# Will this change to a Trainium2 kernel pass its check?

The kernel runs 3 model parts in a row (mamba780, stable3, mt5d) on the 8 cores of one Trainium2 chip. It is written with Tile and Bass and kept as a source tree under src/, which a build step joins into one file. The check builds it, runs it in the instruction-level simulator with the race detector on, and compares the outputs with a reference. The source before the change passes.

## The change

~~~diff
--- a/src/schedule.py
+++ b/src/schedule.py
@@ -21,10 +21,12 @@
     m = mamba_plan.Weights(core)
     m_out = mamba_out.Output(core, m)
     s = stable_plan.Weights(core)
-    for i in range(3):
-        s.load(i)
     kt = stable_keys.Transposer(core)
-    for i in range(6):
+    s.load(0)
+    kt.load(0)
+    s.load(1)
+    s.load(2)
+    for i in range(1, 6):
         kt.load(i)
     s.load_small(core)
     t_gains = mt5_plan.Gains(core)
@@ -35,18 +37,18 @@
     m_out.send(*mamba.front(core, m, early))
     folded.begin()
     folded.tile(0)
+    kt.pump(CHUNK)
     y0 = m_out.finish()
     folded.tile(1)
     folded.tile(2)
     folded.rows()
-    kt.pump(CHUNK)
     folded.scale_singles()
-    kt.pump(2, "a")
+    t_gains = t_gains.columns(core)
+    tab = tables.Tables(core, s)
+    kt.pump(3, "a")
     cached = stable_plan.Values(core)
     xn = norm.normalized(core, s, y0)
-    kt.pump(3, "a")
-    t_gains = t_gains.columns(core)
-    tab = tables.Tables(core, s)
+    kt.pump(2, "a")
     h = norm.transposed(core, s, xn)
     new_token = qkv.Turned(core, s, qkv.project(h, folded))
     turned = new_token.queries()
~~~

## Review

The change moves key loads, kt.pump calls, t_gains.columns and tables.Tables within src/schedule.py. What does src/schedule.py contain around these calls, and in which order do they stand?

~~~text
$ cat -n src/schedule.py | sed -n '1,80p'
1	from src.common.consts import Consts
2	from src.common.warm import Warmer
3	from src.handover import Handover
4	from src.mamba780 import layer as mamba
5	from src.mamba780 import outproj as mamba_out
6	from src.mamba780 import plan as mamba_plan
7	from src.mt5d import layer as mt5
8	from src.mt5d import memory as mt5_memory
9	from src.mt5d import norm as mt5_norm
10	from src.mt5d import plan as mt5_plan
11	from src.mt5d import selfattn as mt5_self
12	from src.mt5d.blocks import PAIRS, SLOTS, Heads
13	from src.stable3 import fold, norm, oproj, qkv, scores, softmax, tables, values
14	from src.stable3 import keys as stable_keys
15	from src.stable3 import plan as stable_plan
16	CHUNK = 5
17	def run(core):
18	    nc, stream = core.nc, core.stream
19	    nc.scalar.preload_act_table_set(Consts.LN_EXP)
20	    core.consts = Consts(core)
21	    m = mamba_plan.Weights(core)
22	    m_out = mamba_out.Output(core, m)
23	    s = stable_plan.Weights(core)
24	    for i in range(3):
25	        s.load(i)
26	    kt = stable_keys.Transposer(core)
27	    for i in range(6):
28	        kt.load(i)
29	    s.load_small(core)
30	    t_gains = mt5_plan.Gains(core)
31	    folded = fold.Fold(core, s)
32	    def early():
33	        s.small_vectors(core)
34	        folded.diagonals(m.acts)
35	    m_out.send(*mamba.front(core, m, early))
36	    folded.begin()
37	    folded.tile(0)
38	    y0 = m_out.finish()
39	    folded.tile(1)
40	    folded.tile(2)
41	    folded.rows()
42	    kt.pump(CHUNK)
43	    folded.scale_singles()
44	    kt.pump(2, "a")
45	    cached = stable_plan.Values(core)
46	    xn = norm.normalized(core, s, y0)
47	    kt.pump(3, "a")
48	    t_gains = t_gains.columns(core)
49	    tab = tables.Tables(core, s)
50	    h = norm.transposed(core, s, xn)
51	    new_token = qkv.Turned(core, s, qkv.project(h, folded))
52	    turned = new_token.queries()
53	    kt.pump(2, "av")
54	    new_token.keys_and_values()
55	    spread = scores.spread_queries(core, s, tab, turned, kt)
56	    out = stable_plan.Output(core)
57	    own = new_token.own_scores()
58	    sc, sm = scores.CacheScores(core, s, kt, spread), softmax.Softmax(core, s)
59	    mix = values.Mix(core, s, tab, sm.p)
60	    sc.chunk(CHUNK)
61	    sc.chunk(CHUNK)
62	    sm.row_parts(0, sc.out)
63	    sc.chunk(CHUNK)
64	    cached.load_last()
65	    out.load("near")
66	    sm.row_maximum(0, own, 2)
67	    sc.chunk()
68	    sm.exponents(0, sc.out, 3)
69	    sm.row_parts(1, sc.out)
70	    sc.chunk()
71	    sm.row_maximum(1, own, 2)
72	    sc.chunk()
73	    sm.exponents(1, sc.out, 3)
74	    sm.row_parts(2, sc.out)
75	    mix.group_total(0)
76	    mix.chunk(0, cached)
77	    sm.row_maximum(2, own, 2)
78	    mix.chunk(1, cached)
79	    handover = Handover(core, s)
80	    sm.exponents(2, sc.out, 3)
~~~

Those lines showed the order: three s.load calls, six kt.load calls, then pumps of 5, 2, 3 and 2 between the other phases. How does the Transposer's pump in src/stable3/keys.py allocate tiles and choose engines?

~~~text
$ cat -n src/stable3/keys.py | sed -n '1,80p'
1	from src.common.transpose import transpose
2	from src.common.types import BF, P
3	from src.stable3 import config as c
4	from src.stable3 import plan
5	PER_BANK = 8
6	CHUNK_BLOCKS = plan.CHUNK // 2 * c.BLOCKS
7	UNITS = c.PAIRS * c.BLOCKS // PER_BANK
8	PER_CHUNK = CHUNK_BLOCKS // PER_BANK
9	class Transposer:
10	    BEFORE, BESIDE = (0, 1, 6, 7), (0, 1, 4, 7)
11	    def __init__(self, core):
12	        self.core, self.keys = core, plan.Keys(core)
13	        self.done, self.chunks = 0, []
14	        self.load = self.keys.load
15	    def block(self, pair, k):
16	        i = pair * c.BLOCKS + k
17	        assert i < self.done * PER_BANK, "this block has not been transposed"
18	        return self.chunks[i // CHUNK_BLOCKS][:, i % CHUNK_BLOCKS, :]
19	    def pump(self, units, engines="vavav", banks=BEFORE):
20	        for n in range(min(units, UNITS - self.done)):
21	            self._step(self.done, engines[n % len(engines)], banks[self.done % len(banks)])
22	            self.done += 1
23	    def _bank(self, b):
24	        return self.core.arena.bank(b, [P, PER_BANK, P], BF, name=f"s_kt{self.done}bank{b}")
25	    def _step(self, unit, engine, bank):
26	        ps = self._bank(bank)
27	        self._fill(unit)(ps)
28	        self._empty(unit)(self.core.nc.scalar if engine == "a" else self.core.nc.vector, ps)
29	    def _fill(self, unit):
30	        chunk, at = divmod(unit * PER_BANK, CHUNK_BLOCKS)
31	        if at == 0:
32	            self.chunks.append(self.keys.transposed_chunk(chunk))
33	        flat = self.keys.raw[chunk][:].rearrange("p b f -> p (b f)")
34	        def fill(ps):
35	            for j in range(PER_BANK):
36	                last = transpose(self.core, ps[:, j, :], flat[:, (at + j) * P : (at + j + 1) * P])
37	            return last
38	        return fill
39	    def _empty(self, unit):
40	        chunk, at = divmod(unit * PER_BANK, CHUNK_BLOCKS)
41	        dst = self.chunks[chunk][:, at : at + PER_BANK, :]
42	        scalar = self.core.nc.scalar
43	        return lambda engine, ps: (engine.copy if engine is scalar else engine.tensor_copy)(dst, ps[:])
~~~

By default, pump in keys.py places unit n in bank BEFORE[n mod 4], from (0, 1, 6, 7), through core.arena.bank. Which other places in src/ take banks, and where is arena.bank defined?

~~~text
$ grep -rnE '\.bank\(|def bank|banks=|class Arena' src
src/stable3/norm.py:28:        ps = core.arena.bank(bank, [P, blocks, P], BF, name=f"s_xt{bank}")
src/stable3/values.py:13:        self.total = core.arena.bank(5, [P, c.HEADS, c.B], name="s_lps")
src/stable3/values.py:31:        self.sums = core.arena.bank(0, [P, c.PAIRS, 2, c.HEADS], name="s_ops")
src/stable3/values.py:38:        ps = core.arena.bank((4, 7, 2)[i % 3], [P, PAIRS_A_CHUNK, parts, c.HEADS], name=f"s_pvps{i}")
src/stable3/tables.py:23:        ps = core.arena.bank(1, [P, c.BLOCKS, c.E], BF, name="s_tableps")
src/stable3/fold.py:41:        ps = self.core.arena.bank(PAIRS[self.turn % 2], [P, 2, 512], name=f"s_foldps{k}")
src/stable3/scores.py:10:        kt.pump(1, banks=kt.BEFORE)
src/stable3/scores.py:11:        ps = core.arena.bank(3 - k % 2, [P, c.PAIRS, 2, c.HEADS], name=f"s_qsps{k}")
src/stable3/scores.py:30:            self.ps = self.core.arena.bank(5 + bank, [P, PAIRS_A_BANK, c.COMBOS, c.HEADS], name=f"s_sps{bank}")
src/stable3/softmax.py:21:        ps = self.core.arena.bank(bank, [c.B, c.HEADS, c.SHI], name=f"s_maxps{g}")
src/stable3/softmax.py:29:        ps = core.arena.bank(bank, [P, GROUP], BF, name=f"s_maxrow{g}")
src/stable3/qkv.py:33:        ps = core.arena.bank(2, [c.E, c.HEADS, c.B], BF, name="s_qtps")
src/stable3/oproj.py:11:    ps = core.arena.bank(5, [P, c.NEAR], name="s_nearps")
src/stable3/oproj.py:24:            self.ps = self.core.arena.bank(0, [P, c.FAR], name="s_farps")
src/stable3/keys.py:19:    def pump(self, units, engines="vavav", banks=BEFORE):
src/stable3/keys.py:24:        return self.core.arena.bank(b, [P, PER_BANK, P], BF, name=f"s_kt{self.done}bank{b}")
src/mamba780/mix.py:7:    ps = core.arena.bank(6, [P, c.T], name="m_linkps")
src/mamba780/mix.py:14:    ps = core.arena.bank(2, [P, c.VB, P], BF, name="m_valps")
src/mamba780/mix.py:31:    ps = core.arena.bank(3, [P, c.VB, c.T], name="m_mixps")
src/mamba780/mix.py:50:    total = core.arena.bank(2, [P, 1], name="m_sqps")
src/mamba780/inproj.py:10:        ps = a.bank(bank, [P, count, c.T], BF, name=f"m_xt{bank}")
src/mamba780/inproj.py:23:    ps = a.bank(6, [P, c.T], F32, name="m_rps")
src/mamba780/inproj.py:31:        self.ps = core.arena.bank(bank, [P, blocks, c.T], F32, name=name)
src/mamba780/decay.py:8:    ps = core.arena.bank(6, [P, c.HEADS], F32, name="m_dtps")
src/mamba780/decay.py:23:    ps = a.bank(6, [P, c.HEADS], F32, name="m_runps")
src/mamba780/decay.py:29:        ps = a.bank(bank, [P, len(heads), c.T], F32, name=f"m_runb{bank}")
src/mamba780/vectors.py:23:        ps = core.arena.bank(7, [P, c.HEADS, c.KD], BF, name="m_wdtps")
src/mamba780/conv.py:20:    ps = core.arena.bank(bank, [P, len(blocks), c.T], name=f"m_conv{bank}")
src/mamba780/outproj.py:20:            ps = core.arena.bank(4 + b, [P, PER_BANK], name=f"m_yps{b}")
src/mamba780/outproj.py:35:        ps = core.arena.bank(1, [P, c.COLS], name="m_ysum")
src/common/warm.py:6:        self.out = core.arena.bank(bank, [P, COLS], F32, name="warm_" + name)
src/common/arena.py:33:class Arena:
src/common/arena.py:46:    def bank(self, first, shape, dtype=F32, name=None):
src/common/vectors.py:7:    ps = core.arena.bank(bank, [P, n + n % 2], BF, name=name)
src/common/vectors.py:11:    ps = core.arena.bank(bank, [partitions, row.shape[1]], name=name)
src/mt5d/selfattn.py:21:    ps = core.arena.bank(4, [c.T, 3, c.COLS], name="t_qkvps")
src/mt5d/selfattn.py:28:    banks = [core.arena.bank(5 + i, [P, c.KD, c.T], BF, name=f"t_qktps{i}") for i in range(2)]
src/mt5d/norm.py:16:    raw = core.arena.bank(2, [P, c.KD, c.T], BF, name="t_xtps")
src/mt5d/norm.py:20:    scaled = core.arena.bank(3, [P, c.KD, c.T], BF, name="t_xnps")
src/mt5d/norm.py:31:    ps = core.arena.bank(bank, [P, c.MINE], name=name + "ps")
(51 lines in all)
~~~

The bank list names s_foldps as a shared candidate. How does src/common/arena.py track overlap and release between tiles at one place?

~~~text
$ cat -n src/common/arena.py | sed -n '1,80p'
1	from src.common.types import BF, BYTES, F32
2	BANK = 2048
3	SBUF_PLAN = {
4	    "kt": (0, 71_680),
5	    "vc": (71_680, 51_200),
6	    "vlast": (61_440, 10_240),
7	    "l1": (71_680, 51_200),
8	    "wqkv": (122_880, 38_496),
9	    "so": (122_880, 20_480),
10	    "l2b": (143_360, 17_920),
11	    "mw": (161_376, 33_952),
12	    "l2": (161_376, 33_952),
13	    "keep": (195_328, 17_248),
14	    "tw": (0, 61_440),
15	    "tm": (71_680, 51_200),
16	    "l3": (161_376, 33_952),
17	}
18	def size_of(shape, dtype):
19	    need = BYTES[dtype]
20	    for n in shape[1:]:
21	        need *= n
22	    return -(-need // 32) * 32
23	class Region:
24	    def __init__(self, arena, name):
25	        self.arena, self.name = arena, name
26	        self.at, self.size = SBUF_PLAN[name]
27	        self.end = self.at + self.size
28	    def tile(self, shape, dtype=BF, name=None):
29	        need = size_of(shape, dtype)
30	        assert self.at + need <= self.end, f"region {self.name} is full at {name}: {need} > {self.end - self.at}"
31	        offset, self.at = self.at, self.at + need
32	        return self.arena.place(offset, shape, dtype, name)
33	class Arena:
34	    def __init__(self, sbuf, psum):
35	        self.sbuf, self.psum = sbuf, psum
36	        self.places = {}
37	    def region(self, name):
38	        return Region(self, name)
39	    def place(self, offset, shape, dtype, name):
40	        self.places[name] = (offset, size_of(shape, dtype))
41	        return self.sbuf.tile(list(shape), dtype, offset=offset, name=name)
42	    def over(self, old, shape, dtype=BF, name=None):
43	        at, size = self.places[old]
44	        assert size_of(shape, dtype) <= size, f"{name} does not fit over {old}"
45	        return self.place(at, shape, dtype, name)
46	    def bank(self, first, shape, dtype=F32, name=None):
47	        return self.psum.tile(list(shape), dtype, offset=first * BANK, name=name)
~~~

Fold phases surround the moved pump and use bank PAIRS for s_foldps. Which banks, engines and tiles do begin, tile, rows and scale_singles in src/stable3/fold.py touch?

~~~text
$ cat -n src/stable3/fold.py | sed -n '1,80p'
1	from src.common.matmul import BankGroup
2	from src.common.types import ALU, BF, P
3	from src.stable3 import config as c
4	HALF = 3 * c.COLS // 2
5	BLOCK = 120
6	BLOCKS = 2 * HALF // BLOCK
7	PAIRS = (2, 6)
8	class Fold:
9	    def __init__(self, core, w):
10	        self.core, self.w, self.turn = core, w, 0
11	    def diagonals(self, spare):
12	        self.diag = spare.tile([P, c.KD, P], BF, name="s_gaindiag")
13	        gains = self.w.gains[:, 0, :].unsqueeze(2).to_broadcast([P, c.KD, P])
14	        self.core.nc.gpsimd.affine_select(
15	            out=self.diag[:], in_=gains, pattern=[[0, c.KD], [-1, P]], compare_op=ALU.is_equal, fill=0.0, base=0, channel_multiplier=1
16	        )
17	        self.parts = spare.tile([P, 2, BLOCKS], BF, name="s_biasparts")
18	    def begin(self):
19	        nc, bank = self.core.nc, self.core.arena.bank
20	        self.ps, self.columns = bank(4, [P, 2, 512], name="s_qkvps"), bank(0, [P, BLOCKS], name="s_biasps")
21	        self.halves = [BankGroup(nc, BLOCKS + c.KX) for _ in range(2)]
22	        self.bias = BankGroup(nc, c.KD * BLOCKS)
23	    def add(self, half, lhsT, k):
24	        self.halves[half](self.ps[:, half, :HALF], lhsT, self.w.columns(k, half * HALF, (half + 1) * HALF))
25	    def tile(self, i):
26	        for k in self.w.blocks_of(i):
27	            if k >= c.KX:
28	                continue
29	            twins = [k, k + c.KX] if k + c.KX < c.KD else [k]
30	            for j in twins:
31	                for m in range(BLOCKS):
32	                    self.bias(self.columns[:, m : m + 1], self.w.columns(j, m * BLOCK, m * BLOCK + P), self.w.gains[:, 1, j : j + 1])
33	            if len(twins) == 2:
34	                self._scale(k, twins)
35	    def scale_singles(self):
36	        for k in range(c.KD - c.KX, c.KX):
37	            own = self.w.columns(k, 0, 2 * HALF)
38	            self.core.nc.vector.tensor_scalar(own, own, self.w.gains32[:, 0, k : k + 1], None, op0=ALU.mult)
39	    def _scale(self, k, twins):
40	        nc, own = self.core.nc, self.w.columns(k, 0, 2 * HALF)
41	        ps = self.core.arena.bank(PAIRS[self.turn % 2], [P, 2, 512], name=f"s_foldps{k}")
42	        for half in range(2):
43	            for n, j in enumerate(twins):
44	                cols = self.w.columns(j, half * HALF, (half + 1) * HALF)
45	                nc.tensor.matmul(ps[:, half, :HALF], lhsT=self.diag[:, j, :], rhs=cols, start=n == 0, stop=n == 1)
46	        (nc.vector.tensor_copy if self.turn % 2 else nc.scalar.copy)(own.rearrange("p (i f) -> p i f", i=2), ps[:, :, :HALF])
47	        self.turn += 1
48	    def rows(self):
49	        nc, parts, ident = self.core.nc, self.parts, self.core.consts.ident
50	        nc.vector.tensor_copy(parts[:, 0, :], self.columns[:])
51	        nc.vector.scalar_tensor_tensor(parts[:, 1, :], parts[:, 0, :], -1.0, self.columns[:], op0=ALU.mult, op1=ALU.add)
52	        for m in range(BLOCKS):
53	            half, first = divmod(m * BLOCK, HALF)
54	            for i in range(2):
55	                column = parts[:BLOCK, i, m : m + 1].to_broadcast([BLOCK, P])
56	                self.halves[half](self.ps[:, half, first : first + BLOCK], column, ident[:BLOCK, :BLOCK])
~~~

fold.py line 20 opens s_biasps in bank 0 at begin, and rows reads it on lines 50-51; the moved pump opens s_kt0bank0 in bank 0 between. Nothing in arena.py guards that, as it passes an offset to psum.tile, so the pool decides what an overlap means. Where do the pools of src/ get created?

~~~text
$ grep -rnE 'tile_pool|TileContext|release|add_dep|priority|Arena\(|alloc_' src
src/main.py:33:        core = Core(tc, ins, outs, Arena(sbuf, psum))
src/common/stream.py:25:        self.sems = [core.tc.alloc_semaphore(f"stream{i}") for i in range(DEPTH)]
~~~

The grep shows Arena(sbuf, psum) at src/main.py line 33. Which pools does src/main.py open over SBUF and PSUM, with which options?

~~~text
$ cat -n src/main.py | sed -n '1,60p'
1	from src import schedule
2	from src.common.arena import Arena
3	from src.common.core import Core
4	from src.common.stream import Stream
5	ALL = ("core_a", "core_b", "hbm")
6	def input_shard_spec():
7	    cols = (None, ALL)
8	    return {
9	        "mamba780_w_z": cols,
10	        "mamba780_w_dt": cols,
11	        "mamba780_dt_bias": (ALL,),
12	        "mamba780_a_log": (ALL,),
13	        "mamba780_skip": (ALL,),
14	        "mamba780_g_o": (ALL,),
15	        "mamba780_w_o": (ALL, None),
16	        "stable3_w_q": cols,
17	        "stable3_w_k": cols,
18	        "stable3_w_v": cols,
19	        "stable3_k_past": (None, ALL, None, None),
20	        "stable3_v_past": (None, ALL, None, None),
21	        "mt5d_w_q": cols,
22	        "mt5d_w_ck": cols,
23	        "mt5d_w_cv": cols,
24	        "mt5d_w_k": cols,
25	        "mt5d_w_v": cols,
26	        "mt5d_w_gate": cols,
27	        "mt5d_w_up": cols,
28	        "mt5d_w_down": cols,
29	    }
30	def tile_stack_mamba780_stable3_mt5d_kernel(tc, ins, outs):
31	    nc = tc.nc
32	    with tc.sbuf_pool(name="arena", bufs=1) as sbuf, tc.psum_pool(name="banks", bufs=1) as psum:
33	        core = Core(tc, ins, outs, Arena(sbuf, psum))
34	        core.stream = Stream(core)
35	        with tc.manual_schedule():
36	            schedule.run(core)
~~~

main.py opens both pools with bufs=1 and manual_schedule. The pool decides what a bank reopened at an explicit offset means for s_biasps. Which pages in docs/ speak of pools, offsets, slots and release?

~~~text
$ grep -rnE 'offset=|overlap.*(tile|pool|slot)|(releas|evict).*(tile|slot)|stale' docs
(library or docs, not printed)
~~~

The docs grep pointed to docs/trainium-docs/programming-models/02-tile.md lines 48-65 on tiles placed by offset. What does that page say about a tile used after another took its bytes?

~~~text
$ cat -n docs/trainium-docs/programming-models/02-tile.md | sed -n '44,70p'
(library or docs, not printed)
~~~

The page says that a tile's first write waits for the last use of tiles written earlier on its bytes, so s_kt0bank0 would wait for s_biasps. The same page holds further lines on manual scheduling and tile releases. Which lines of docs/trainium-docs/programming-models/02-tile.md speak of manual_schedule and cycles?

~~~text
$ grep -rnE 'manual_schedule|tile_critical|cycle of|deadlock|done=' docs/trainium-docs/programming-models/02-tile.md
(library or docs, not printed)
~~~

The grep pointed to lines 140-195 of 02-tile.md. What do they say on manual order?

~~~text
$ cat -n docs/trainium-docs/programming-models/02-tile.md | sed -n '138,200p'
(library or docs, not printed)
~~~

By 02-tile.md line 184, inside a manual_schedule region without engines=, as in main.py line 35, every engine issues in written order. The hazards include bank 0 between s_biasps and s_kt0bank0, and bank 6 of unit 2. Hazard one also needs the engine of the transposes that fill s_kt0bank0. Which engine does transpose in src/common/transpose.py use, and does it open any tile of its own?

~~~text
$ cat -n src/common/transpose.py | sed -n '1,40p'
1	def transpose(core, out, in_):
2	    n = in_.shape[0]
3	    ident = core.consts.ident if out.dtype == core.consts.ident[:].dtype else core.consts.ident32
4	    return core.nc.tensor.transpose(out, in_, ident[:n, :n])
5	def transpose_blocks(core, out, src, blocks):
6	    width = out.shape[0]
7	    for i, j in enumerate(blocks):
8	        transpose(core, out[:, i, :], src[:, j * width : (j + 1) * width])
~~~

transpose is on PE, and the fold lines showed s_biasps read in rows. Does the check meet the wait cycle on bank 0?

## Verdict

1. The change moves kt.pump(CHUNK) from behind folded.rows() to directly behind folded.tile(0); it also reorders loads, tables and gains.
2. fold.py line 20 puts s_biasps in bank 0. Line 32 writes it on PE in tile(0), and again in tile(1) and tile(2). Lines 50-51 read it in rows.
3. keys.py line 10 puts unit 0 in bank 0; transpose.py line 4 fills it on PE. Before the change, rows stood ahead of that fill, so its wait for the last use of s_biasps could be met.
4. 02-tile.md line 48 makes a first write wait for the last use of earlier tiles on its bytes. Now that last use, in rows, needs the bias matmuls of tile(1) and tile(2), which stand behind the fill on PE. main.py line 35 and 02-tile.md line 184 fix that order. The fill waits for rows, and rows waits for matmuls behind the fill: a cycle.
5. Bank 6: s_foldps (fold.py lines 41-46) is opened, filled and emptied without another pump between, so it adds waits, likely no cycle.

Forecast: deadlock.

## The check

~~~text
tile_stack_mamba780_stable3_mt5d.py: 45 modules, 1716 lines
E   concourse.bass_interp.DeadlockException: Deadlock detected!
E   Tile s_v0_1035 (needed by I-2937, InstRemoteWaitInc from src/common/stream.py:37) is waiting for a slot of tag 'offset=71680 bytes=10240 bufs=1 align_bytes=32' of pool 'arena' (bufs=1); live tiles on the bytes of that tag's free slots: m_every_199, m_x_128.
E   Tile s_kt0bank0_766 (needed by I-768, InstMatmult from src/common/transpose.py:4) is waiting for a slot of tag 'offset=0 bytes=2048 bufs=1 align_bytes=32' of pool 'banks' (bufs=1); all of that tag's slots are held by s_biasps_677.
E   If the tiles on a line above must be live at the same time, raise bufs= for their tag or give some of them another tag.
E   If tiles on the same bytes must be live at the same time, give one of them other bytes, for example with offset= or a larger ring window.
Core 0 deadlocked waiting for tile slot s_v0_1035 (space=SB, bytes=1310720, tag=Some("offset=71680 bytes=10240 bufs=1 align_bytes=32_arena_95")) in I-2937
Core 0 deadlocked waiting for tile slot s_kt0bank0_766 (space=PSUM, bytes=262144, tag=Some("offset=0 bytes=2048 bufs=1 align_bytes=32_banks_98")) in I-768
(cores stuck: [0]; every core's waits and its program are in check.log)
1 failed
~~~

## Finding the cause

The message confirmed that s_kt0bank0 waits for the slot held by s_biasps, and that s_v0 waits for m_every and m_x. Tables' tiles now come first in l2, under which l3 lies. Does src/schedule.py write l3 tiles while tab is still used?

~~~text
$ cat -n src/schedule.py | sed -n '28,107p'
28	    s.load(2)
29	    for i in range(1, 6):
30	        kt.load(i)
31	    s.load_small(core)
32	    t_gains = mt5_plan.Gains(core)
33	    folded = fold.Fold(core, s)
34	    def early():
35	        s.small_vectors(core)
36	        folded.diagonals(m.acts)
37	    m_out.send(*mamba.front(core, m, early))
38	    folded.begin()
39	    folded.tile(0)
40	    kt.pump(CHUNK)
41	    y0 = m_out.finish()
42	    folded.tile(1)
43	    folded.tile(2)
44	    folded.rows()
45	    folded.scale_singles()
46	    t_gains = t_gains.columns(core)
47	    tab = tables.Tables(core, s)
48	    kt.pump(3, "a")
49	    cached = stable_plan.Values(core)
50	    xn = norm.normalized(core, s, y0)
51	    kt.pump(2, "a")
52	    h = norm.transposed(core, s, xn)
53	    new_token = qkv.Turned(core, s, qkv.project(h, folded))
54	    turned = new_token.queries()
55	    kt.pump(2, "av")
56	    new_token.keys_and_values()
57	    spread = scores.spread_queries(core, s, tab, turned, kt)
58	    out = stable_plan.Output(core)
59	    own = new_token.own_scores()
60	    sc, sm = scores.CacheScores(core, s, kt, spread), softmax.Softmax(core, s)
61	    mix = values.Mix(core, s, tab, sm.p)
62	    sc.chunk(CHUNK)
63	    sc.chunk(CHUNK)
64	    sm.row_parts(0, sc.out)
65	    sc.chunk(CHUNK)
66	    cached.load_last()
67	    out.load("near")
68	    sm.row_maximum(0, own, 2)
69	    sc.chunk()
70	    sm.exponents(0, sc.out, 3)
71	    sm.row_parts(1, sc.out)
72	    sc.chunk()
73	    sm.row_maximum(1, own, 2)
74	    sc.chunk()
75	    sm.exponents(1, sc.out, 3)
76	    sm.row_parts(2, sc.out)
77	    mix.group_total(0)
78	    mix.chunk(0, cached)
79	    sm.row_maximum(2, own, 2)
80	    mix.chunk(1, cached)
81	    handover = Handover(core, s)
82	    sm.exponents(2, sc.out, 3)
83	    new = sm.new_weights(own)
84	    mix.chunk(2, cached)
85	    mix.group_total(1)
86	    mix.chunk(3, cached)
87	    t = mt5_plan.Weights(core, t_gains, handover.mem_side)
88	    t.load_memory()
89	    t.load_qkv()
90	    t.load_memory_weights()
91	    t.load_square("o")
92	    mix.group_total(2)
93	    mix.begin(new, new_token.v)
94	    mix.fold(range(0, 3))
95	    mix.chunk(4, cached)
96	    mix.chunk(5, cached)
97	    mix.fold(range(3, 5))
98	    mix.fold(range(5, 6))
99	    mixes = handover.mixes(mix.finish())
100	    memt = mt5_memory.transposed(core, t)
101	    keys, vals = mt5_memory.project(core, t, memt)
102	    mask = mt5_self.causal(core, t)
103	    h_self, h_cross = Heads(core, t, PAIRS, "t_qself"), Heads(core, t, SLOTS, "t_qcross")
104	    Warmer(core, 7, "mixes").run(8)
105	    x2 = handover.near(out, y0)
106	    handover.source_keys(keys)
107	    far = oproj.Far(core, s, mixes, out, y0, x2)
~~~

The l3 and l2 regions share bytes from 161376 on, so l3 writers matter for the moved tables. Which lines of src/ place tiles in the small region or in the acts region?

~~~text
$ grep -rnE 'small\.tile|small = |w\.small|acts\.tile|\btab\b|tab\.|late\.tile' src
src/stable3/norm.py:7:    nc, t = core.nc, w.small.tile
src/stable3/norm.py:24:    h = w.small.tile([P, size + P - c.B], BF, name="s_h")
src/stable3/values.py:9:        nc, t, parts = core.nc, w.late.tile, len(c.PARTS)
src/stable3/values.py:22:        core, nc, t, parts = self.core, self.core.nc, self.w.late.tile, len(c.PARTS)
src/stable3/tables.py:6:        nc, ident, small = core.nc, core.consts.ident, w.small
src/stable3/tables.py:7:        grid = small.tile([P, c.BLOCKS, c.COMBOS], F32, name="s_grid")
src/stable3/tables.py:15:        self.holds = small.tile([P, len(c.PARTS)], F32, name="s_holds")
src/stable3/tables.py:19:        self.spread = small.tile([c.E, c.COMBOS, c.E], BF, name="s_spread")
src/stable3/tables.py:21:        self.fold = small.tile([P, c.BLOCKS, P], BF, name="s_fold")
src/stable3/plan.py:10:        self.small = core.arena.region("l2")
src/stable3/plan.py:37:        ins, small = core.ins, core.consts.keep
src/stable3/plan.py:38:        self.rows = small.tile([2 * c.KD, P], BF, name="s_rows")
src/stable3/plan.py:41:        self.angle_row = small.tile([1, 2 * c.HALF], BF, name="s_anglerow")
src/stable3/scores.py:8:    out = w.small.tile([P, len(c.PARTS), c.PAIRS, c.HEADS], BF, name="s_qspread")
src/stable3/scores.py:24:        self.out = w.small.tile([P, c.B * c.SLO], F32, name="s_s")
src/stable3/softmax.py:7:        t = w.small.tile
src/stable3/qkv.py:12:        t = w.small.tile
src/stable3/qkv.py:23:            part = self.w.small.tile([c.B, count, 2, n], F32, name=f"s_{name}{i}")
src/stable3/qkv.py:36:        columns = self.w.small.tile([c.E, c.B, c.HEADS], BF, name="s_qt")
src/stable3/qkv.py:45:        self.prod = self.w.small.tile([c.B, c.HEADS, c.E], F32, name="s_qk")
src/stable3/qkv.py:48:        own = self.w.small.tile([c.B, c.HEADS], F32, name="s_own")
src/stable3/oproj.py:14:    own = w.late.tile([c.B, c.NEAR], BF, name="s_ynear")
src/stable3/oproj.py:31:        own = self.w.late.tile([c.B, c.FAR], BF, name="s_yfar")
src/stable3/oproj.py:35:        self.every = self.w.late.tile([c.B, CORES, c.FAR], BF, name="s_rest")
src/handover.py:11:        self.every = w.late.tile([s.E, self.size + s.PAD], BF, name="s_every")
src/mamba780/mix.py:9:    link = w.acts.tile([P, c.T], BF, name="m_link")
src/mamba780/mix.py:17:    out = w.acts.tile([P, c.HEADS, c.E], BF, name="m_vdt")
src/mamba780/mix.py:22:    out = w.acts.tile([P, c.VB], F32, name="m_skip")
src/mamba780/mix.py:28:    nc, t = core.nc, w.acts.tile
src/mamba780/mix.py:41:    nc, t = core.nc, w.acts.tile
src/mamba780/mix.py:53:    sums = w.acts.tile([P, 2], BF, name="m_sums")
src/mamba780/inproj.py:8:    xg = w.acts.tile([P, c.KD, c.T], BF, name="m_xg")
src/mamba780/inproj.py:17:    total = w.acts.tile([P, 1], F32, name="m_ss")
src/mamba780/inproj.py:18:    junk = w.acts.tile([P, c.D], BF, name="m_junk")
src/mamba780/inproj.py:20:    r = w.acts.tile([P, 1], F32, name="m_r")
src/mamba780/inproj.py:22:    diag = w.acts.tile([P, P], F32, name="m_rdiag")
src/mamba780/inproj.py:25:    spread = w.acts.tile([P, c.T], F32, name="m_rspread")
src/mamba780/layer.py:35:    gate = w.acts.tile([P, c.VB, c.T], BF, name="m_gate")
src/mamba780/decay.py:5:    nc, t = core.nc, w.acts.tile
src/mamba780/decay.py:19:    nc, a, t, upto = core.nc, core.arena, w.acts.tile, core.consts.upto_bf
(70 lines in all)
~~~

The pumped units need banks that no accumulating tile holds, and vectors.py had not been read. What stands in check.log on the held slots?

~~~text
$ grep -rnE 'waiting for a slot|held by|live tiles|deadlocked waiting' check.log
2:Core 0, ins I-769, InstMatmult from src/common/transpose.py:4 deadlocked waiting for instruction I-768, InstMatmult from src/common/transpose.py:4 to start in instruction I-769
3:Core 0, ins I-770, InstMatmult from src/common/transpose.py:4 deadlocked waiting for instruction I-769, InstMatmult from src/common/transpose.py:4 to start in instruction I-770
4:Core 0, ins I-770, InstMatmult from src/common/transpose.py:4 deadlocked waiting for instruction I-768, InstMatmult from src/common/transpose.py:4 to start in instruction I-770
5:Core 0, ins I-771, InstMatmult from src/common/transpose.py:4 deadlocked waiting for instruction I-770, InstMatmult from src/common/transpose.py:4 to start in instruction I-771
6:Core 0, ins I-771, InstMatmult from src/common/transpose.py:4 deadlocked waiting for instruction I-768, InstMatmult from src/common/transpose.py:4 to start in instruction I-771
7:Core 0, ins I-771, InstMatmult from src/common/transpose.py:4 deadlocked waiting for instruction I-769, InstMatmult from src/common/transpose.py:4 to start in instruction I-771
8:Core 0, ins I-772, InstMatmult from src/common/transpose.py:4 deadlocked waiting for instruction I-768, InstMatmult from src/common/transpose.py:4 to start in instruction I-772
9:Core 0, ins I-772, InstMatmult from src/common/transpose.py:4 deadlocked waiting for instruction I-770, InstMatmult from src/common/transpose.py:4 to start in instruction I-772
10:Core 0, ins I-772, InstMatmult from src/common/transpose.py:4 deadlocked waiting for instruction I-769, InstMatmult from src/common/transpose.py:4 to start in instruction I-772
11:Core 0, ins I-772, InstMatmult from src/common/transpose.py:4 deadlocked waiting for instruction I-771, InstMatmult from src/common/transpose.py:4 to start in instruction I-772
12:Core 0, ins I-773, InstMatmult from src/common/transpose.py:4 deadlocked waiting for instruction I-768, InstMatmult from src/common/transpose.py:4 to start in instruction I-773
13:Core 0, ins I-773, InstMatmult from src/common/transpose.py:4 deadlocked waiting for instruction I-772, InstMatmult from src/common/transpose.py:4 to start in instruction I-773
14:Core 0, ins I-773, InstMatmult from src/common/transpose.py:4 deadlocked waiting for instruction I-770, InstMatmult from src/common/transpose.py:4 to start in instruction I-773
15:Core 0, ins I-773, InstMatmult from src/common/transpose.py:4 deadlocked waiting for instruction I-769, InstMatmult from src/common/transpose.py:4 to start in instruction I-773
16:Core 0, ins I-773, InstMatmult from src/common/transpose.py:4 deadlocked waiting for instruction I-771, InstMatmult from src/common/transpose.py:4 to start in instruction I-773
17:Core 0, ins I-774, InstMatmult from src/common/transpose.py:4 deadlocked waiting for instruction I-768, InstMatmult from src/common/transpose.py:4 to start in instruction I-774
[cut]
~~~

s_v0 waits for m_every and m_x. Which engines and tiles does src/common/exchange.py use in send, so that a pump ahead of finish can be judged?

~~~text
$ cat -n src/common/exchange.py | sed -n '1,40p'
1	from src.common.types import CORES
2	GROUP = [list(range(CORES))]
3	TO_ALL = "R p f -> S p R f"
4	BY_RECEIVER = "R p (S f) -> S p R f"
5	class Exchange:
6	    def __init__(self, core, *outs, stream=None):
7	        self.outs = outs
8	        self.scope = core.tc.collective(replica_groups=GROUP, shared_outs=list(outs), sems=len(outs), stream=stream)
9	        self.cc = self.scope.__enter__()
10	        self.sent = 0
11	    def send(self, *sources, patterns=None, alone=False):
12	        cc, first = self.cc, self.sent
13	        self.sent += len(sources)
14	        outs, sems = self.outs[first : self.sent], cc.sems[first : self.sent]
15	        patterns = patterns or [TO_ALL] * len(sources)
16	        incs = []
17	        for dst, src, sem, pattern in zip(outs, sources, sems, patterns):
18	            form = {"rearrange" if pattern == BY_RECEIVER else "repeat": pattern}
19	            incs.append(cc.remote_dma_broadcast_einops(dst, src, remote_sem=sem, **form))
20	        for dst, sem, inc in zip(outs, sems, incs):
21	            cc.wait_inc(sem, inc, acquire=[dst], block_collective=alone)
22	        if self.sent == len(self.outs):
23	            self.scope.__exit__(None, None, None)
24	def gather(core, dst, src, pattern=TO_ALL, stream=None):
25	    Exchange(core, dst, stream=stream).send(src, patterns=[pattern])
~~~

schedule.py uses tab before line 100, where the mt5 memory code starts, so no l3 cycle showed. The check.log lines named blocked transposes from I-768 on; the exchange lines named no PE work, and vectors.py stays unread. Do five units in banks 1, 2, 3, 6 and 7 build and pass?

The message names s_kt0bank0, needed by the PE transpose I-768, waiting for the bank 0 slot held by s_biasps. fold.py line 20 opens s_biasps; tile(0) writes it, and its last use is the read in rows (lines 50-51). The change moved kt.pump(CHUNK) to schedule.py line 40, where unit 0 takes bank 0 from BEFORE in keys.py line 10. The transposes wait for rows, rows waits for the bias matmuls of tile(1) and tile(2) on lines 42-43, and manual_schedule keeps these behind the transposes on PE. The other wait, of s_v0 for m_every and m_x, follows: finish, on line 41, uses both and stands behind the blocked pump.

~~~diff
--- a/src/schedule.py
+++ b/src/schedule.py
@@ -37,7 +37,7 @@
     m_out.send(*mamba.front(core, m, early))
     folded.begin()
     folded.tile(0)
-    kt.pump(CHUNK)
+    kt.pump(CHUNK, banks=(1, 2, 3, 6, 7))
     y0 = m_out.finish()
     folded.tile(1)
     folded.tile(2)
~~~

The build will likely order the kernel and the check pass, since units 0 to 4 then take banks 1, 2, 3, 6 and 7, whose earlier tiles, such as s_foldps, have their last use before the pump. The least certain part is the unread bank use of vectors.py.

~~~text
tile_stack_mamba780_stable3_mt5d.py: 45 modules, 1716 lines
Relative error of output 0 in the simulator: 4.538e-03
Relative error of output 1 in the simulator: 5.551e-03
Relative error of output 2 in the simulator: 8.415e-03
1 passed
~~~

## Why

The change placed kt.pump(CHUNK) in src/schedule.py between folded.tile(0) and folded.tile(1). Unit 0 of src/stable3/keys.py then put s_kt0bank0 in bank 0, where s_biasps of src/stable3/fold.py was still in use. Its PE transposes waited for the slot of s_biasps, whose last use, in rows, needed bias matmuls of tile(1) and tile(2), written later on PE. Inside a manual_schedule() region without engines=, as in src/main.py, every engine issues its instructions in written order (02-tile.md). Tile's scheduler refused the build, naming both tiles. With banks 1, 2, 3, 6 and 7 the check passed. That patch gave all five units other banks, so the runs do not isolate unit 0; unit 4 had also been on bank 0.

The first pump held behind rows with bank 0, and between tile(0) and tile(1) without it, but failed between them with bank 0.

Read before the verdict: src/schedule.py:1-80, src/stable3/keys.py:1-80, src/common/arena.py:1-80, src/stable3/fold.py:1-80, src/main.py:1-60, docs/trainium-docs/programming-models/02-tile.md:44-70, docs/trainium-docs/programming-models/02-tile.md:138-200, src/common/transpose.py:1-40.
